# Will this change to a Trainium2 kernel pass its check?

The kernel runs 3 model parts in a row (vith, minicpm2, bitnet) on the 8 cores of one Trainium2 chip. It is written with Tile and Bass and kept as a source tree under src/, which a build step joins into one file. The check builds it, runs it in the instruction-level simulator with the race detector on, and compares the outputs with a reference. The source before the change passes.

## The change

~~~diff
--- a/src/schedule.py
+++ b/src/schedule.py
@@ -35,12 +35,12 @@
     weave(k, "v_oproj0", v_oproj.run(k, V0))
     v_oproj.share(k, V0)
     weave(k, "v_attn1", v_attention.run(k, V1), (stream.beside(2), 0, 1), (warm(k, 0, 6, 3), 0, 1))
-    weave(k, "v_norm0", v_norms.second(k, V0), (v_oproj.run(k, V1), 0, 1))
+    weave(k, "v_norm0", v_norms.second(k, V0), (v_oproj.run(k, V1, banks=(0, 1, 3, 4)), 0, 1))
     v_norms.share(k, V0)
     v_oproj.share(k, V1)
     weave(k, "b_keys", b_cache.turns(k, [(lo, min(60, lo + 8), 3 + i % 5, i % 2 == 0) for i, lo in enumerate(range(0, 60, 8))]), (m_mlp.clear(k), 4, 1))
     k.stage = "v_mlp"
-    weave(k, "v_up0", v_norms.second(k, V1), (v_mlp.up(k, V0, banks=(0, 1, 3, 4), lag=3), 0, 1), (stream.beside(6), 0, 1))
+    weave(k, "v_up0", v_mlp.up(k, V0, banks=(0, 1, 3, 4, 5), lag=4), (v_norms.second(k, V1), 1, 1), (stream.beside(6), 0, 1))
     v_norms.share(k, V1)
     weave(k, "v_down0", v_mlp.down(k, V0), (stream.beside(3), 0, 1))
     v_oproj.share(k, V0)
--- a/src/vith/oproj.py
+++ b/src/vith/oproj.py
@@ -1,12 +1,12 @@
 from src.common import exchange, partial
 from src.vith.config import HEADS, TILES
-BANKS = (0, 1)
-def run(k, part):
+BANKS = (0, 1, 2)
+def run(k, part, banks=BANKS):
     sb, n = k.sb, part.name
     yield from partial.project(
         k, part, sb[f"v_part{n}"][:], range(TILES),
         lambda s, m: sb["v_wo"][:, s, m * 128 : (m + 1) * 128], lambda s: sb[f"v_mix{n}"][:, s, :],
-        HEADS, BANKS, ["v_wo", f"v_mix{n}"],
+        HEADS, banks, ["v_wo", f"v_mix{n}"],
     )
 def share(k, part):
     exchange.swap(k, k.sb[f"v_rs{part.name}"][:], k.sb[f"v_part{part.name}"][:])
~~~

## Review

The change moves PSUM banks of v_oproj, and reorders v_up0 so that v_mlp.up of V0 leads and v_norms.second of V1 trails by one. Which stages surround v_norm0 and v_up0 in src/schedule.py?

~~~text
$ cat -n src/schedule.py | sed -n '1,75p'
1	from src.bitnet import cache as b_cache, down as b_down, mix as b_mix, mlp as b_mlp, norms as b_norms, oproj as b_oproj, qkv as b_qkv, rope as b_rope, scores as b_scores, tables as b_tables
2	from src.common import consts, vectors
3	from src.common.matmul import warm
4	from src.common.parts import A, B, C, V0, V1
5	from src.common.section import weave
6	from src.minicpm2 import attention as m_attention, mlp as m_mlp, norms as m_norms, oproj as m_oproj, output as m_output, qkv as m_qkv, tables as m_tables
7	from src.vith import attention as v_attention, embed, mlp as v_mlp, norms as v_norms, oproj as v_oproj, output as v_output, qkv as v_qkv
8	STAGES = ["start", "v_qkv", "v_attn", "v_mlp", "m_ab", "m_c", "b_attn", "b_oproj", "b_mlp", "tail", "end"]
9	def _start(k, stream):
10	    embed.load(k)
11	    embed.load_vectors(k)
12	    weave(k, "vectors_clear", vectors.clear(k))
13	    consts.build(k)
14	    stream.now(3)
15	    vectors.load(k)
16	    weave(k, "embed", embed.turn(k))
17	    for half in (V0, V1):
18	        weave(k, f"v_first{half.name}", v_norms.first(k, half))
19	        v_norms.share(k, half)
20	    m_tables.load(k, k.nc.sync)
21	    b_tables.load(k, k.nc.sync)
22	    m_tables.build(k)
23	    weave(k, "vectors", vectors.turn(k, 3))
24	    for half in (V0, V1):
25	        weave(k, f"v_bias{half.name}", v_norms.add_bias(k, half, "vith_b_o"))
26	    weave(k, "warm_start", warm(k, 3, 1, 8))
27	def _vith(k, stream):
28	    k.stage = "v_qkv"
29	    weave(k, "v_qkv0", v_qkv.run(k, V0), (stream.beside(6), 0, 1))
30	    weave(k, "v_qkv1", v_qkv.run(k, V1), (stream.beside(6), 0, 1))
31	    weave(k, "m_tables", m_tables.turn(k))
32	    weave(k, "b_tables", b_tables.build(k))
33	    k.stage = "v_attn"
34	    weave(k, "v_attn0", v_attention.run(k, V0), (stream.beside(6), 0, 1), (warm(k, 0, 6, 3), 0, 1))
35	    weave(k, "v_oproj0", v_oproj.run(k, V0))
36	    v_oproj.share(k, V0)
37	    weave(k, "v_attn1", v_attention.run(k, V1), (stream.beside(2), 0, 1), (warm(k, 0, 6, 3), 0, 1))
38	    weave(k, "v_norm0", v_norms.second(k, V0), (v_oproj.run(k, V1), 0, 1))
39	    v_norms.share(k, V0)
40	    v_oproj.share(k, V1)
41	    weave(k, "b_keys", b_cache.turns(k, [(lo, min(60, lo + 8), 3 + i % 5, i % 2 == 0) for i, lo in enumerate(range(0, 60, 8))]), (m_mlp.clear(k), 4, 1))
42	    k.stage = "v_mlp"
43	    weave(k, "v_up0", v_norms.second(k, V1), (v_mlp.up(k, V0, banks=(0, 1, 3, 4), lag=3), 0, 1), (stream.beside(6), 0, 1))
44	    v_norms.share(k, V1)
45	    weave(k, "v_down0", v_mlp.down(k, V0), (stream.beside(3), 0, 1))
46	    v_oproj.share(k, V0)
47	    weave(k, "v_up1", v_mlp.up(k, V1), (stream.beside(4), 0, 1))
48	    weave(k, "v_down1", v_mlp.down(k, V1, every=5), (_v0_to_m(k), 0, 1), (stream.beside(2), 0, 1))
49	    m_norms.share(k, A)
50	    m_norms.share(k, B)
51	    v_oproj.share(k, V1)
52	def _v0_to_m(k):
53	    yield from v_output.finish(k, V0)
54	    for part in (A, B):
55	        yield from m_norms.first(k, part, k.dve.count)
56	def _v1_to_m(k):
57	    yield from v_output.finish(k, V1)
58	    yield from m_norms.first(k, C, k.dve.count)
59	def _minicpm2(k, stream):
60	    k.stage = "m_ab"
61	    weave(k, "m_qkva", warm(k, 3, 1, 8), (m_qkv.run(k, A), 0, 1), (m_norms.keep_input(k, A), 0, 1))
62	    weave(k, "m_attna", m_attention.run(k, A), (m_qkv.run(k, B), 0, 1), (stream.beside(5), 0, 1))
63	    weave(k, "m_oproja", m_oproj.run(k, A))
64	    m_oproj.share(k, A)
65	    weave(k, "m_firstc", _v1_to_m(k), (stream.beside(2), 0, 1), (m_norms.keep_input(k, B), 3, 1))
66	    m_norms.share(k, C)
67	    weave(k, "m_attnb0", m_attention.run(k, B, (0,)), (warm(k, 0, 4, 2), 0, 1))
68	    weave(k, "m_norm2a", m_norms.second(k, A), (m_norms.keep_input(k, C), 2, 1))
69	    m_norms.share(k, A)
70	    weave(k, "m_attnb1", m_attention.run(k, B, (1,)), (v_output.turn(k, V0, (1, 2)), 0, 1), (warm(k, 0, 4, 3), 0, 1))
71	    v_output.store(k, V0)
72	    weave(k, "m_gatea", m_mlp.gate_up(k, A, every=12, lag=1), (m_attention.run(k, B, (2,)), 0, 1), (stream.beside(6), 0, 1))
73	    weave(k, "m_downa", m_mlp.down(k, A))
74	    m_oproj.share(k, A)
75	    weave(k, "m_oprojb", m_oproj.run(k, B, banks=(0, 1, 3, 4)))
~~~

src/schedule.py lines 38 to 46 show v_norms.second of V1 at line 43 as the lead of v_up0, and v_norms.share(V1) at line 44. The meaning of the tuple numbers was not shown. How does weave in src/common/section.py step its streams?

~~~text
$ cat -n src/common/section.py | sed -n '1,80p'
1	from contextlib import contextmanager
2	SETS = 3
3	class Line:
4	    def __init__(self, tc, name):
5	        self.sem, self.count = tc.alloc_semaphore(name), 0
6	    def mark(self, inst):
7	        inst.then_inc(self.sem, 1)
8	        self.count += 1
9	        return self.count
10	def wait(engine, line, count):
11	    if count:
12	        engine.wait_ge(line.sem, count)
13	class Lines:
14	    def __init__(self, tc):
15	        self.sets = [{n: Line(tc, f"{n}{i}") for n in ("pe", "act", "dve", "pool")} for i in range(SETS)]
16	        self.turn = 0
17	    def next(self):
18	        self.turn += 1
19	        lines = self.sets[self.turn % SETS]
20	        for line in lines.values():
21	            line.count = 0
22	        return lines
23	@contextmanager
24	def section(k, name):
25	    lines = k.lines.next()
26	    k.pe, k.act, k.dve, k.pool = (lines[n] for n in ("pe", "act", "dve", "pool"))
27	    k.done = {}
28	    with k.tc.tile_critical(name=name, done=k.done):
29	        yield
30	        for line in lines.values():
31	            if line.count:
32	                k.done.setdefault((line.sem, line.count), [])
33	def weave(k, name, main, *others):
34	    with section(k, name):
35	        for i, _ in enumerate(main):
36	            for stage, first, every in others:
37	                if i >= first and (i - first) % every == 0:
38	                    next(stage, None)
39	        for stage, _, _ in others:
40	            for _ in stage:
41	                pass
~~~

The diff gives v_oproj.run three banks by default and four in v_norm0, passed on to partial.project. How does partial.project in src/common take its banks, and which waits and signals does it set?

~~~text
$ cat -n src/common/partial.py | sed -n '1,60p'
1	from src.common.matmul import pipeline
2	from src.common.section import wait
3	def project(k, part, out, tiles, lhs, rhs, steps, banks, reads, every=None):
4	    nc, w = k.nc, part.width
5	    view = out.rearrange("p r (t n) -> p r t n", n=w)
6	    each = min(4, 512 // part.count)
7	    cuts = [tiles[i : i + each] for i in range(0, len(tiles), each)]
8	    groups = [(128, part.count, [[(lhs(s, m), rhs(s)) for s in range(steps)] for m in cut]) for cut in cuts]
9	    def take(g, ps, v):
10	        line, engine, copy = (k.act, nc.scalar, nc.scalar.copy) if g % 2 else (k.dve, nc.vector, nc.vector.tensor_copy)
11	        wait(engine, k.pe, v)
12	        dst = view[:, :, cuts[g][0] : cuts[g][-1] + 1, :]
13	        return line, line.mark(copy(dst, ps.rearrange("p (t r n) -> p r t n", t=len(cuts[g]), n=w)))
14	    yield from pipeline(k, groups, banks, take, every)
15	    k.finish(pe=[*banks, *reads], dve=[*banks, *k.named(out)], act=[*banks, *k.named(out)])
~~~

The diff lets v_mlp.up of V0 lead v_up0 with banks 0, 1, 3, 4, 5 and lag 4. How does src/vith/mlp.py use banks and lag, and which tiles does it read and write?

~~~text
$ cat -n src/vith/mlp.py | sed -n '1,70p'
1	from src.common import partial
2	from src.common.hw import FN, LN_EXP
3	from src.common.matmul import pipeline
4	from src.common.section import wait
5	from src.common.vectors import column
6	from src.vith.config import HID_TILES, TILES
7	BANKS = (0, 1)
8	def up(k, part, lo=0, hi=HID_TILES, banks=BANKS, lag=0):
9	    nc, sb, n = k.nc, k.sb, part.name
10	    h = sb[f"v_hall{n}"][:].rearrange("p r (t n) -> p r t n", n=part.width)
11	    b0 = column("vith_b_up").start
12	    groups = [(128, part.count, [[(sb["v_wup"][:, t, m * 128 : (m + 1) * 128], h[:, :, t, :]) for t in range(TILES)]]) for m in range(lo, hi)]
13	    def take(g, ps, v):
14	        m = lo + g
15	        if g == 0:
16	            nc.scalar.preload_act_table_set("gelu_apprx_tanh_and_others")
17	        wait(nc.scalar, k.pe, v)
18	        return k.act, k.act.mark(nc.scalar.activation(sb[f"v_hid{n}"][:, m, :], ps, FN.Gelu_apprx_tanh, bias=sb["vec"][:, b0 + m : b0 + m + 1]))
19	    yield from pipeline(k, groups, banks, take, lag=lag)
20	    nc.scalar.preload_act_table_set(LN_EXP)
21	    k.finish(pe=[*banks, "v_wup", f"v_hall{n}"], act=[*banks, "vec", f"v_hid{n}"])
22	def down(k, part, every=None):
23	    sb, n = k.sb, part.name
24	    yield from partial.project(
25	        k, part, sb[f"v_part{n}"][:], range(TILES),
26	        lambda s, m: sb["v_wdown"][:, s, m * 128 : (m + 1) * 128], lambda s: sb[f"v_hid{n}"][:, s, :],
27	        HID_TILES, BANKS, ["v_wdown", f"v_hid{n}"], every,
28	    )
~~~

The diff moves v_norms.second of V1 behind v_mlp.up in v_up0. Which banks and tiles does src/vith/norms.py use in second and share?

~~~text
$ cat -n src/vith/norms.py | sed -n '1,70p'
1	from src.common import exchange, norm, residual
2	from src.common.hw import ALU
3	from src.common.vectors import column
4	from src.vith.config import TILES
5	def share(k, part):
6	    exchange.gather(k, k.sb[f"v_hall{part.name}"][:], k.sb[f"v_h{part.name}"][:].rearrange("p t n -> p (t n)"))
7	def first(k, part):
8	    x, tag = k.sb["v_xperm"][:, :, part.slots], f"v{part.name}"
9	    squared = yield from norm.center(k, tag, x, x, k.sb["v_ga"][:])
10	    yield from norm.scale(k, tag, k.sb[f"v_h{part.name}"][:], range(TILES), squared, bias=k.sb["v_ba"][:])
11	def add_bias(k, part, name):
12	    x = k.sb[f"v_x{part.name}"]
13	    bias = norm.along(k.sb["vec"][:, column(name)], part.width)
14	    k.dve.mark(k.nc.vector.tensor_tensor(x[:], x[:], bias, op=ALU.add))
15	    k.finish(dve=[f"v_x{part.name}", "vec"])
16	    yield
17	def second(k, part):
18	    n, sb, tag = part.name, k.sb, f"v{part.name}"
19	    x, x16 = sb[f"v_x{n}"][:], sb[f"v_x16{n}"][:]
20	    x_at, x16_at = yield from residual.add(k, x, sb[f"v_rs{n}"][:], norm.BANK, copy16=x16)
21	    squared = yield from norm.center(k, tag, x, x16, sb["vec"][:, column("vith_g_m")], x_at, x16_at)
22	    yield from norm.scale(k, tag, sb[f"v_h{n}"][:], range(TILES), squared, bias=sb["vec"][:, column("vith_b_m")])
23	    yield from add_bias(k, part, "vith_b_down")
~~~

weave steps its streams in one critical section, and norms.second uses norm.BANK, a value not yet shown. Hazards: bank overlap with norm.BANK; lag against bank count; Gelu and LN_EXP tables; engine order across cores. How does pipeline apply banks and lag?

~~~text
$ cat -n src/common/matmul.py | sed -n '1,70p'
1	from src.common.section import wait
2	def pipeline(k, groups, banks, take, every=None, lag=0):
3	    assert lag < len(banks)
4	    pe, free, filled, issued = k.nc.tensor, {}, [], 0
5	    def evacuate():
6	        g, ps, count = filled.pop(0)
7	        free[banks[g % len(banks)]] = take(g, ps, count)
8	    for g, (rows, cols, products) in enumerate(groups):
9	        bank = banks[g % len(banks)]
10	        if bank in free:
11	            wait(pe, *free[bank])
12	        ps = k.bank(bank, rows, cols * len(products))
13	        for i, steps in enumerate(products):
14	            for s, (lhsT, rhs) in enumerate(steps):
15	                mm = pe.matmul(ps[:, i * cols : (i + 1) * cols], lhsT=lhsT, rhs=rhs, start=s == 0, stop=s == len(steps) - 1)
16	                issued += 1
17	                if every and issued % every == 0 and (s < len(steps) - 1 or i < len(products) - 1):
18	                    yield
19	        filled.append((g, ps, k.pe.mark(mm)))
20	        if len(filled) > lag:
21	            evacuate()
22	        yield
23	    while filled:
24	        evacuate()
25	def warm(k, bank, steps, count):
26	    for step in range(steps):
27	        for _ in range(count):
28	            mm = k.nc.tensor.matmul(k.bank(bank, 128, 512), lhsT=k.sb["ident"][:], rhs=k.sb["filler"][:], start=True, stop=True)
29	        k.pe.mark(mm)
30	        if step == steps - 1:
31	            k.finish(pe=[bank, "ident", "filler"])
32	        yield
~~~

The earlier lines did not give the value of norm.BANK, which decides the overlap with bank 5 or bank 2. What is its value, and which engines and waits do center and scale use in src/common/norm.py?

~~~text
$ cat -n src/common/norm.py | sed -n '1,80p'
1	from src.common.hw import ALU, BF16, CORES, F32, FN
2	from src.common.section import wait
3	BANK, STAT_BANK = 2, 7
4	WIDE = 12 * 32
5	_LIVES = (("v0", "start", "v_mlp"), ("v1", "start", "v_mlp"), ("ma", "v_mlp", "m_ab"), ("mb", "v_mlp", "b_attn"), ("mc", "m_ab", "b_mlp"), ("b", "m_c", "end"))
6	ENTRIES = [
7	    (f"nm_{kind}_{name}", (128, size), dtype, first, last)
8	    for name, first, last in _LIVES
9	    for kind, size, dtype in (("sq", WIDE, BF16), ("xg", WIDE, F32), ("row", 64, F32))
10	]
11	def spread(ap, tiles):
12	    return ap.unsqueeze(1).broadcast_to([ap.shape[0], tiles, ap.shape[1]])
13	def along(ap, n):
14	    return ap.unsqueeze(2).broadcast_to([ap.shape[0], ap.shape[1], n])
15	def flat(buffer, tiles, n):
16	    return buffer[:, 0 : tiles * n].rearrange("p (t n) -> p t n", n=n)
17	def column_sums(k, ps, src, tiles):
18	    for i, t in enumerate(tiles):
19	        mm = k.nc.tensor.matmul(ps, lhsT=k.sb["ones"][:], rhs=src[:, t, :], start=i == 0, stop=i == len(tiles) - 1)
20	    return k.pe.mark(mm)
21	def rstd(k, row, ps, width, after):
22	    act = k.nc.scalar
23	    wait(act, k.pe, after)
24	    v = k.act.mark(act.activation(row, ps, FN.Ln, bias=k.sb["eps"][:], scale=1.0 / width))
25	    wait(act, k.act, v)
26	    return k.act.mark(act.activation(row, row, FN.Exp, scale=-0.5))
27	def center(k, tag, x, x16, gain, x_at=0, x16_at=0):
28	    nc, tiles, n = k.nc, x.shape[1], x.shape[2]
29	    sq, xg = (flat(k.sb[f"nm_{kind}_{tag}"], tiles, n) for kind in ("sq", "xg"))
30	    mean = k.bank(STAT_BANK, 128, n)
31	    wait(nc.tensor, k.dve, x16_at)
32	    v = column_sums(k, mean, x16, range(tiles))
33	    wait(nc.vector, k.dve, x_at)
34	    wait(nc.vector, k.pe, v)
35	    v = k.dve.mark(nc.vector.scalar_tensor_tensor(xg, spread(mean, tiles), -1.0 / (128 * tiles), x, op0=ALU.mult, op1=ALU.add))
36	    wait(nc.scalar, k.dve, v)
37	    v = k.act.mark(nc.scalar.activation(sq, xg, FN.Square))
38	    wait(nc.vector, k.act, v)
39	    k.dve.mark(nc.vector.tensor_tensor(xg, xg, along(gain, n), op=ALU.mult))
40	    k.finish(pe=[STAT_BANK, "ones", *k.named(x16)], dve=[STAT_BANK, f"nm_xg_{tag}", *k.named(x, gain)], act=[f"nm_sq_{tag}", f"nm_xg_{tag}"])
41	    yield
42	    return v
43	def runs(tiles_of):
44	    out, first = [], 0
45	    for i in range(1, len(tiles_of) + 1):
46	        if i == len(tiles_of) or tiles_of[i] != tiles_of[i - 1] + 1:
47	            out.append((first, i, tiles_of[first]))
48	            first = i
49	    return out
50	def squares(k, tag, x, gain, tiles_of, x_at=0):
51	    nc, n = k.nc, x.shape[2]
52	    sq = flat(k.sb[f"nm_sq_{tag}"], x.shape[1], n)
53	    xg = flat(k.sb[f"nm_xg_{tag}"], len(tiles_of), n)
54	    wait(nc.scalar, k.dve, x_at)
55	    wait(nc.vector, k.dve, x_at)
56	    squared = k.act.mark(nc.scalar.activation(sq, x, FN.Square))
57	    for first, last, at in runs(tiles_of):
58	        v = k.dve.mark(nc.vector.tensor_tensor(xg[:, first:last, :], x[:, at : at + last - first, :], along(gain[:, first:last], n), op=ALU.mult))
59	    k.finish(act=[f"nm_sq_{tag}", *k.named(x)], dve=[f"nm_xg_{tag}", *k.named(x, gain)])
60	    yield
61	    return squared
62	def scale(k, tag, out, tiles_of, squared, bias=None):
63	    nc, n, tiles = k.nc, out.shape[2], out.shape[1]
64	    have = max(tiles_of) + 1
65	    sq, xg = flat(k.sb[f"nm_sq_{tag}"], have, n), flat(k.sb[f"nm_xg_{tag}"], tiles, n)
66	    row, ps = k.sb[f"nm_row_{tag}"][:, 0:n], k.bank(STAT_BANK, 128, n, col0=256)
67	    wait(nc.tensor, k.act, squared)
68	    v = column_sums(k, ps, sq, tiles_of)
69	    v = rstd(k, row, ps, 128 * len(tiles_of), v)
70	    wait(nc.vector, k.act, v)
71	    wait(nc.vector, k.dve, k.dve.count)
72	    if bias is None:
73	        k.dve.mark(nc.vector.tensor_tensor(out, xg, spread(row, tiles), op=ALU.mult))
74	    else:
75	        v = k.dve.mark(nc.vector.tensor_tensor(xg, xg, spread(row, tiles), op=ALU.mult))
76	        wait(nc.vector, k.dve, v)
77	        k.dve.mark(nc.vector.tensor_tensor(out, xg, along(bias, n), op=ALU.add))
78	    k.finish(pe=[STAT_BANK, "ones", f"nm_sq_{tag}"], act=[STAT_BANK, "eps", f"nm_row_{tag}"], dve=[f"nm_row_{tag}", f"nm_xg_{tag}", *k.named(out, *([bias] if bias is not None else []))])
79	    yield
~~~

norm.BANK is 2 and STAT_BANK is 7, so banks 0, 1, 3, 4, 5 avoid both; the first Gelu table load falls with lag 4. matmul.py line 3 asserts that lag is below the bank count and 4 is below 5. src/vith/norms.py line 20 calls residual.add with v_rs of the part and norm.BANK; its body was not shown. Which engines, PSUM bank and waits does residual.add use?

~~~text
$ cat -n src/common/residual.py | sed -n '1,50p'
1	from src.common.hw import ALU, CORES
2	from src.common.section import wait
3	def add(k, x, rs, bank, scale=1.0, copy16=None, keep=True):
4	    nc, tiles, n = k.nc, x.shape[1], x.shape[2]
5	    size = tiles * n
6	    assert size <= 512, "one bank"
7	    ps = k.bank(bank, 128, size)
8	    for r in range(CORES):
9	        mm = nc.tensor.matmul(ps, lhsT=k.sb["ident"][:], rhs=rs[:, r, :], start=r == 0, stop=r == CORES - 1)
10	    v = k.pe.mark(mm)
11	    wait(nc.vector, k.pe, v)
12	    x_at = copy_at = 0
13	    for out in ([copy16] if copy16 is not None else []) + ([x] if keep else []):
14	        v = k.dve.mark(nc.vector.scalar_tensor_tensor(out, ps.rearrange("p (t n) -> p t n", n=n), scale, x, op0=ALU.mult, op1=ALU.add))
15	        x_at, copy_at = (v, copy_at) if out is x else (x_at, v)
16	    k.finish(pe=[bank, "ident", *k.named(rs)], dve=[bank, *k.named(x, *([copy16] if copy16 is not None else []))])
17	    yield
18	    return x_at, copy_at
~~~

src/schedule.py line 41 shows b_keys, through b_cache.turns of src/bitnet/cache.py, turning with banks 3 + i % 5 just before v_up0, which now takes bank 5 too; its releases were not shown. Does its finish name each bank that it wrote, bank 5 among them?

~~~text
$ cat -n src/bitnet/cache.py | sed -n '1,45p'
1	from src.common.section import wait
2	def turns(k, jobs):
3	    nc, free = k.nc, {}
4	    for lo, hi, bank, by_act in jobs:
5	        engine, copy, line = (nc.scalar, nc.scalar.copy, k.act) if by_act else (nc.vector, nc.vector.tensor_copy, k.dve)
6	        if bank in free:
7	            wait(nc.tensor, *free[bank])
8	        ps = k.bank16(bank, 128, (hi - lo) * 128)
9	        for c in range(hi - lo):
10	            tr = nc.tensor.transpose(ps[:, c * 128 : (c + 1) * 128], k.sb["b_kraw"][:, lo + c, :], k.sb["ident"][:])
11	        wait(engine, k.pe, k.pe.mark(tr))
12	        free[bank] = line, line.mark(copy(k.sb["b_kt"][:, lo:hi, :].rearrange("p c s -> p (c s)"), ps))
13	        k.finish(pe=[bank, "b_kraw", "ident"], **{"act" if by_act else "dve": [bank, "b_kt"]})
14	        yield
~~~

src/vith/mlp.py line 6 imports TILES and HID_TILES from src/vith/config.py, and their values were not shown. What are their values, since they fix the number of groups, bank turns and steps?

~~~text
$ cat -n src/vith/config.py | sed -n '1,40p'
1	NAME = "vith"
2	WIDTH = 1280
3	TILES = WIDTH // 128
4	HEADS = 2
5	DIM = 80
6	MINE = HEADS * DIM
7	HIDDEN = 640
8	HID_TILES = HIDDEN // 128
9	SCALE = 0.111803399
10	EPS = 1e-06
~~~

HIDDEN 640 over 128 gives five groups, so by the weave lines scale, with Ln and Exp, precedes the Gelu table load at group 4. The diff gives v_oproj0 bank 2, and src/schedule.py lines 29 and 30 run v_qkv before it. Which engines read that bank in src/vith/qkv.py, and does finish list it for each?

~~~text
$ cat -n src/vith/qkv.py | sed -n '6,42p'
6	ORDER = [("v_wv", "vith_b_v", "v_vt"), ("v_wq", "vith_b_q", "v_q"), ("v_wk", "vith_b_k", "v_k")]
7	def run(k, part):
8	    nc, sb, vec = k.nc, k.sb, k.sb["vec"]
9	    h = sb[f"v_hall{part.name}"][:].rearrange("p r (t n) -> p r t n", n=part.width)
10	    jobs = [(w, column(b).start + j, out, j) for w, b, out in ORDER for j in range(HEADS)]
11	    groups = [(DIM, part.count, [[(sb[w][:, t, j * DIM : (j + 1) * DIM], h[:, :, t, :]) for t in range(TILES)]]) for w, _, _, j in jobs]
12	    def take(g, ps, v):
13	        _, b, out, j = jobs[g]
14	        dst, bias = sb[out][:, j, part.cols], vec[0:DIM, b : b + 1]
15	        if out == "v_q":
16	            wait(nc.vector, k.pe, v)
17	            return k.dve, k.dve.mark(nc.vector.tensor_scalar(dst, ps, bias, SCALE, op0=ALU.add, op1=ALU.mult))
18	        wait(nc.scalar, k.pe, v)
19	        return k.act, k.act.mark(nc.scalar.activation(dst, ps, FN.Identity, bias=bias))
20	    yield from pipeline(k, groups, (0, 1), take)
21	    first = part.first // 128
22	    turned = k.bank16(2, 128, 2 * HEADS * DIM)
23	    wait(nc.tensor, k.act, 2)
24	    for c in range(2):
25	        for j in range(HEADS):
26	            at = (c * HEADS + j) * DIM
27	            tr = nc.tensor.transpose(turned[:, at : at + DIM], sb["v_vt"][:, j, part.first + c * 128 : part.first + (c + 1) * 128], sb["ident"][0:DIM, 0:DIM])
28	    v = k.pe.mark(tr)
29	    wait(nc.vector, k.pe, v)
30	    k.dve.mark(nc.vector.tensor_copy(sb["v_v"][:, first : first + 2, :], turned.rearrange("p (c d) -> p c d", c=2)))
31	    k.finish(
32	        pe=[0, 1, 2, f"v_hall{part.name}", "v_wq", "v_wk", "v_wv", "v_vt", "ident"],
33	        act=[0, 1, "v_vt", "v_k", "vec"],
34	        dve=[0, 1, 2, "v_q", "v_v", "vec"],
35	    )
36	    yield
~~~

The last lines, qkv.py lines 31 to 35, list bank 2 for PE and DVE. The wait inside the collective was not opened. Open question: does the simulator agree with the traced order of banks, tables and waits?

## Verdict

1. The change gives v_oproj0 banks 0 to 2, v_norm0's projection banks 0, 1, 3, 4, and v_mlp.up banks 0, 1, 3, 4, 5 with lag 4, leading v_up0.
2. Bank overlap inside sections: norm.py line 3 puts the residual on bank 2 and the statistics on bank 7. Both woven streams avoid them, and v_oproj0 runs alone.
3. Banks between sections: b_keys uses bank 5, and cache.py line 13 lists it for PE and the copying engine; qkv.py lines 31 to 35 list bank 2; partial.py line 15 and mlp.py line 21 list the new banks.
4. Bank reuse: in both projections matmul.py lines 10 and 11 wait for the last reader, stored with its own line, so alternating DVE and ACT is safe. Five up groups on five banks reuse none, and lag 4 meets the assertion.
5. ACT tables, the heaviest risk: second starts at step 1, so its Ln and Exp come at step 3. The first Gelu load comes at group 4, step 4, before add_bias, which uses DVE. LN_EXP returns at the end.
6. Blocking: waits inside a section name marks already issued. PE needs v_hall0 before v_rs1, the order of schedule.py lines 39 and 40. The collective's inner wait was not read, and stays open with little weight.

Forecast: passes.

## The check

~~~text
tile_stack_vith_minicpm2_bitnet.py: 50 modules, 1678 lines
Relative error of output 0 in the simulator: 3.357e-03
Relative error of output 1 in the simulator: 3.805e-03
Relative error of output 2 in the simulator: 6.495e-03
1 passed
~~~

## What the pass rests on

The check passed with relative errors 3.357e-03, 3.805e-03 and 6.495e-03, without showing why. Step 3 places Ln and Exp before the Gelu table load. Does lib/concourse say whether an activation may run outside the preloaded set?

~~~text
$ grep -rnE 'preload_act_table_set|act_table_set.*(mismatch|not in|wrong|loaded)|def insert_act_table' lib/concourse
(library or docs, not printed)
~~~

The bank choice is the other candidate: a result of v_mlp.up waits four steps in its bank while the residual of V1 passes through bank 2. Does check.log print a tolerance for the relative error?

~~~text
$ grep -rnE 'tol|[Rr]elative|error|limit' check.log
(not printed)
~~~

The log prints relative errors but no tolerance, and the library grep gave only a declaration at bass_core_rust.pyi line 488, so table behaviour stays unknown. The bank choice is traced through printed lines instead. If group 0 of v_mlp.up were held in norm.BANK for four steps, would it come out overwritten?

With lag 4, group 0 of v_mlp.up stays in its PSUM bank from step 0 until ACT reads it at step 4. The five banks avoid norm.BANK, bank 2, where residual.add of V1 writes at step 1 and no wait protects group 0. With bank 2 first in the tuple, PE overwrites group 0 with 320 columns (10 tiles by 32) of the residual before the 256 columns are read. The DVE and ACT chain of the norm orders the accesses, so likely no race is reported and Gelu receives the wrong sums.

~~~diff
--- a/src/schedule.py
+++ b/src/schedule.py
@@ -40,7 +40,7 @@
     v_oproj.share(k, V1)
     weave(k, "b_keys", b_cache.turns(k, [(lo, min(60, lo + 8), 3 + i % 5, i % 2 == 0) for i, lo in enumerate(range(0, 60, 8))]), (m_mlp.clear(k), 4, 1))
     k.stage = "v_mlp"
-    weave(k, "v_up0", v_mlp.up(k, V0, banks=(0, 1, 3, 4, 5), lag=4), (v_norms.second(k, V1), 1, 1), (stream.beside(6), 0, 1))
+    weave(k, "v_up0", v_mlp.up(k, V0, banks=(2, 1, 3, 4, 5), lag=4), (v_norms.second(k, V1), 1, 1), (stream.beside(6), 0, 1))
     v_norms.share(k, V1)
     weave(k, "v_down0", v_mlp.down(k, V0), (stream.beside(3), 0, 1))
     v_oproj.share(k, V0)
~~~

The build likely succeeds and the simulator likely ends without a race. The comparison likely fails with wrong values, since v_hid0's first tile on each core is the Gelu of V1's residual sum.

~~~text
tile_stack_vith_minicpm2_bitnet.py: 50 modules, 1678 lines
Relative error of output 0 in the simulator: 1.681e-01
Relative error of output 1 in the simulator: 1.727e-01
Relative error of output 2 in the simulator: 3.226e-01
E   AssertionError: relative error 1.681241e-01 > 2e-2 in output 0
E   assert 0.168124074394941 < 0.02
1 failed
~~~

## Why

In v_up0, v_mlp.up of V0 puts five groups on five PSUM banks with lag 4, so group 0 waits in its bank from step 0 until ACT's Gelu is issued at step 4 (src/common/matmul.py, src/vith/mlp.py). Meanwhile residual.add of V1 writes norm.BANK, bank 2, at step 1 with no wait for that Gelu; banks 0, 1, 3, 4 and 5 leave bank 2 alone. With bank 2 in place of bank 0 the kernel built and ran, but output 0 had relative error 1.681e-01 against a limit of 2e-2. The runs do not isolate the v_oproj banks, nor the place of Ln and Exp before the Gelu table load. In v_up0, both passing versions kept v_mlp.up's banks apart from the residual's bank 2, and the run that put a waiting group there failed on values.

Read before the verdict: src/schedule.py:1-75, src/common/section.py:1-80, src/common/partial.py:1-60, src/vith/mlp.py:1-70, src/vith/norms.py:1-70, src/common/matmul.py:1-70, src/common/norm.py:1-80, src/common/residual.py:1-50, src/bitnet/cache.py:1-45, src/vith/config.py:1-40, src/vith/qkv.py:6-42.
